# Will this change to a Trainium2 kernel pass its check?

The kernel runs 3 model parts in a row (lintf, moonenc, read2) on the 8 cores of one Trainium2 chip. It is written with Tile and Bass and kept as a source tree under src/, which a build step joins into one file. The check builds it, runs it in the instruction-level simulator with the race detector on, and compares the outputs with a reference. The source before the change passes.

## The change

~~~diff
--- a/src/lintf/program.py
+++ b/src/lintf/program.py
@@ -66,7 +66,8 @@
     start(K)
     spin(4, 15)
     heads(K, spin)
-    spin(5, 12)
+    fill.window(K, WINDOWS[0])
+    spin(4, 3)
     merge.sums(K)
     spin(5, 10)
     merge.normed(K)
@@ -75,7 +76,8 @@
     tables(K)
     moonenc.prepare(K)
     K.act.preload_act_table(AF.Gelu_apprx_tanh)
-    spin(4, 15)
+    spin(4, 12)
+    fill.wait_all(K, K.pe, WINDOWS[0].stop)
     mlp.up(K, 0)
     mlp.up(K, 1)
     for i in (0, 1):
@@ -92,7 +94,7 @@
     K.act.preload_act_table(AF.Exp)
     mlp.bias(K)
     mlp.total(K, 0)
-    fill.window(K, WINDOWS[0])
+    fill.window(K, WINDOWS[1])
     for p in (1, 2, 3):
         mlp.total(K, p)
     mlp.result(K)
--- a/src/moonenc/program.py
+++ b/src/moonenc/program.py
@@ -19,7 +19,7 @@
     K.pool.sem_inc(T.vec, 1)
     for e in (K.pe, K.act, K.dve):
         e.wait_ge(T.vec, 6)
-    fill.wait_all(K, K.pe, WINDOWS[0].stop)
+    fill.wait_all(K, K.pe, WINDOWS[1].stop)
     for l in range(2):
         x = M.x0
         if l == 0:
@@ -34,7 +34,7 @@
             late.window(K, LC.LATE_WINDOWS[0])
             spin(4, 2)
         else:
-            fill.window(K, WINDOWS[2])
+            fill.window(K, WINDOWS[3])
             spin(4, 1)
         normed.turned(K, M.hT, C.GAIN + 2 * l, 0, T.peA, T.acA, T.dvA, l * C.PE_A, l * C.AC_A, l * C.DV_A, rows=3)
         spin(4, 2)
@@ -42,26 +42,26 @@
         project.turn_by_position(K, l)
         if l == 0:
             late.window(K, LC.LATE_WINDOWS[1])
-            spin(0, 6)
+            spin(0, 3)
             late.send(K, 0)
             late.wait_all(K, K.pe, LC.LATE_WINDOWS[1].stop)
         else:
             fill.free(K)
-            fill.window(K, WINDOWS[3])
-            fill.wait_all(K, K.pe, WINDOWS[3].stop)
+            fill.window(K, WINDOWS[4])
+            fill.wait_all(K, K.pe, WINDOWS[4].stop)
             K.pe.wait_ge(T.acC, C.AC_C)
         attend.run(K, l)
         if l == 0:
             late.window(K, LC.LATE_WINDOWS[2])
-            fill.window(K, WINDOWS[1])
-            mlp.merge(K, l, lambda: (late.window(K, LC.LATE_WINDOWS[3]), spin(0, 5), fill.wait_all(K, K.pe, WINDOWS[1].stop)))
+            fill.window(K, WINDOWS[2])
+            mlp.merge(K, l, lambda: (late.window(K, LC.LATE_WINDOWS[3]), spin(0, 5), fill.wait_all(K, K.pe, WINDOWS[2].stop)))
             late.send(K, 1)
             late.wait_all(K, K.pe, 12)
         else:
             late.total(K, 1)
             spin(0, 3)
-            mlp.merge(K, l, lambda: (fill.window(K, WINDOWS[4]), spin(0, 2), K.pe.wait_ge(K.lm.y, 3)))
-            fill.wait_all(K, K.pe, WINDOWS[4].stop)
+            mlp.merge(K, l, lambda: (fill.window(K, WINDOWS[5]), spin(0, 3), K.pe.wait_ge(K.lm.y, 3)))
+            fill.wait_all(K, K.pe, WINDOWS[5].stop)
         mlp.hidden(K, l)
         mlp.second(K, l)
 
--- a/src/order.py
+++ b/src/order.py
@@ -1,15 +1,15 @@
 EARLY = ("l.g_a", "l.b_a", "l.g_m", "l.b_m", "l.b_mup", "m.g_a0", "m.g_m0", "m.g_a1", "m.g_m1")
 FIRST = (
     "l.x0", "l.x1", "l.x2", "l.x3", "l.b_k", "l.b_q", "l.b_v", "l.wk", "l.wq", "l.x4", "l.wv", "l.x5",
-    "l.b_o", "l.wo0", "l.wo1", "l.wu0", "l.wu1", "l.wd", "l.b_mdown", "m.b_dn",
+    "l.b_o", "l.wo0", "l.wo1", "l.wu0", "l.wu1", "l.wd", "r.tab0", "l.b_mdown", "m.b_dn",
 )
 OWN = ("l.xo", "m.cos", "m.sin")
 REST = (
     ("lm", "land_mix", 16), ("lm", "out_mix", 16), "m.up00", "m.up01", "m.b_up0",
-    ("lm", "land_h3", 16), ("lm", "out_h", 64), "r.tab0", "m.wq0", "m.wk0", "m.wv0",
-    ("lm", "land_p3", 16), ("lm", "out_p", 64), "m.wo0", "r.tab1",
+    ("lm", "land_h3", 16), ("lm", "out_h", 64), "r.tab1", "m.wq0", "m.wk0", "m.wv0",
+    ("lm", "land_p3", 16), ("lm", "out_p", 64), "m.wo0", "r.tab2",
     ("mm", "land_qkv0", 16), ("mm", "out_qkv0", 32), "m.dn00", "m.dn01", "m.wq1", "m.wk1", "m.wv1",
-    ("mm", "land_mix0", 16), ("mm", "out_mix0", 16), "r.tab2", "r.tab3",
+    ("mm", "land_mix0", 16), ("mm", "out_mix0", 16), "r.tab3",
     ("mm", "peC", 3), "m.wo1", ("mm", "peC", 8), "m.up10", "m.up11", "m.b_up1",
     ("mm", "land_qkv1", 16), ("mm", "out_qkv1", 32), "m.dn10", "m.dn11", "r.g_m", "r.g_out", "r.tab4",
     ("mm", "land_mix1", 16), ("mm", "out_mix1", 16), "r.gate", "r.up", "r.wd", "r.tab5",
--- a/src/read2/config.py
+++ b/src/read2/config.py
@@ -2,16 +2,17 @@
 KB, KP = 6, 96
 GROUPS, TILES = 6, 8
 HALF = 288
-SLOT = (1, 2, 3, 0, 4, 5)
+SLOT = (2, 1, 3, 0, 4, 5)
 _WINDOWS = (
+    ((5, "act"), (6, "dve"), (5, "act"), (6, "dve")),
     ((5, "act"), (6, "dve"), (5, "act")),
-    ((2, "act"), (3, "dve"), (2, "act")),
+    ((2, "dve"),),
     ((5, "act"), (6, "act")),
-    ((5, "act"), (7, "act"), (6, "act"), (5, "dve"), (7, "dve"), (6, "dve")),
-    ((5, "act"), (7, "act"), (6, "act"), (5, "act")),
+    ((5, "act"), (7, "act"), (6, "act"), (5, "dve"), (7, "dve")),
+    ((5, "act"), (7, "act")),
     ((5, "act"), (7, "act"), (6, "act"), (4, "dve"), (5, "dve"), (7, "dve")),
     ((6, "act"), (7, "dve"), (6, "act")),
-    ((6, "act"), (7, "act"), (4, "dve")),
+    ((6, "act"), (7, "act"), (4, "dve"), (5, "dve")),
 )
 _BLOCKS = [(g, b) for g in range(6) for b in range(4)]
 UNITS = _BLOCKS[:12] + [(0, 4), (1, 4), (2, 4)] + _BLOCKS[12:16] + [(3, 4)] + _BLOCKS[16:20] + [(4, 4)] + _BLOCKS[20:] + [(5, 4)]
--- a/src/read2/program.py
+++ b/src/read2/program.py
@@ -6,16 +6,16 @@
         warm.spin(K.pe, K.c.ident, banks.bank(K.pairs, 3), count)
     K.dve.wait_ge(K.mm.dvC, 15)
     mlp.enter(K)
-    fill.window(K, WINDOWS[5])
+    fill.window(K, WINDOWS[6])
     spin(3)
     mlp.hidden(K)
     spin(4)
     mlp.partial(K)
-    fill.window(K, WINDOWS[6])
+    fill.window(K, WINDOWS[7])
     mlp.residual(K)
     spin(5)
     mlp.total(K)
-    fill.window(K, WINDOWS[7])
+    fill.window(K, WINDOWS[8])
     spin(5)
 def leave(K):
     readout.run(K)
~~~

## Review

The change adds a fill window before merge.sums, raises the index of every existing WINDOWS use by one, changes SLOT from (1,2,3,0,4,5) to (2,1,3,0,4,5), and moves the loads r.tab0, r.tab1 and r.tab2 earlier in src/order.py. Question: which lines in src/ use SLOT, WINDOWS, LATE_WINDOWS, UNITS or the names r.tab?

~~~text
$ grep -rnE 'SLOT|WINDOWS|UNITS|r\.tab|"tab|fill\.' src
src/schedule.py:51:    both = [K.c.ident, K.r.h2A, K.r.rmsA, K.r.tab, K.r.tabT, K.r.tab4, *K.pairs]
src/schedule.py:66:        fill.wait_all(K, K.pool, len(FILL))
src/common/arena.py:8:_lay([("const", 6656), ("turnw", 37440), ("table", 55296), ("read", 13120),
src/order.py:9:    ("lm", "land_h3", 16), ("lm", "out_h", 64), "r.tab0", "m.wq0", "m.wk0", "m.wv0",
src/order.py:10:    ("lm", "land_p3", 16), ("lm", "out_p", 64), "m.wo0", "r.tab1",
src/order.py:12:    ("mm", "land_mix0", 16), ("mm", "out_mix0", 16), "r.tab2", "r.tab3",
src/order.py:14:    ("mm", "land_qkv1", 16), ("mm", "out_qkv1", 32), "m.dn10", "m.dn11", "r.g_m", "r.g_out", "r.tab4",
src/order.py:15:    ("mm", "land_mix1", 16), ("mm", "out_mix1", 16), "r.gate", "r.up", "r.wd", "r.tab5",
src/moonenc/program.py:7:from src.read2.config import WINDOWS
src/moonenc/program.py:22:    fill.wait_all(K, K.pe, WINDOWS[0].stop)
src/moonenc/program.py:34:            late.window(K, LC.LATE_WINDOWS[0])
src/moonenc/program.py:37:            fill.window(K, WINDOWS[2])
src/moonenc/program.py:44:            late.window(K, LC.LATE_WINDOWS[1])
src/moonenc/program.py:47:            late.wait_all(K, K.pe, LC.LATE_WINDOWS[1].stop)
src/moonenc/program.py:49:            fill.free(K)
src/moonenc/program.py:50:            fill.window(K, WINDOWS[3])
src/moonenc/program.py:51:            fill.wait_all(K, K.pe, WINDOWS[3].stop)
src/moonenc/program.py:55:            late.window(K, LC.LATE_WINDOWS[2])
src/moonenc/program.py:56:            fill.window(K, WINDOWS[1])
src/moonenc/program.py:57:            mlp.merge(K, l, lambda: (late.window(K, LC.LATE_WINDOWS[3]), spin(0, 5), fill.wait_all(K, K.pe, WINDOWS[1].stop)))
src/moonenc/program.py:63:            mlp.merge(K, l, lambda: (fill.window(K, WINDOWS[4]), spin(0, 2), K.pe.wait_ge(K.lm.y, 3)))
src/moonenc/program.py:64:            fill.wait_all(K, K.pe, WINDOWS[4].stop)
src/read2/config.py:5:SLOT = (1, 2, 3, 0, 4, 5)
src/read2/config.py:6:_WINDOWS = (
src/read2/config.py:17:UNITS = _BLOCKS[:12] + [(0, 4), (1, 4), (2, 4)] + _BLOCKS[12:16] + [(3, 4)] + _BLOCKS[16:20] + [(4, 4)] + _BLOCKS[20:] + [(5, 4)]
src/read2/config.py:18:FILL = sum(_WINDOWS, ())
src/read2/config.py:19:_ENDS = [sum(map(len, _WINDOWS[: n + 1])) for n in range(len(_WINDOWS))]
src/read2/config.py:20:WINDOWS = [range(end - len(w), end) for w, end in zip(_WINDOWS, _ENDS)]
src/read2/readout.py:25:            mm.chain(pe, out[n], [(R.h2T[:, b, :], R.tabT[:, C.SLOT[g], b, n * 512 : (n + 1) * 512])], start=b == 0, stop=False)
src/read2/plan.py:17:        self.tab = Zone(nc, "table", "r").put("tab", [P, GROUPS * TILES, D], BF)
src/read2/plan.py:19:        self.tabT = Zone(nc, "mlp", "r", span=span).put("tabT", [P, GROUPS, 4, 1024], BF)
src/read2/plan.py:21:        self.tab4 = z.put("tab4", [P, GROUPS, 512], BF)
src/read2/fill.py:17:        g, b = C.UNITS[u]
src/read2/fill.py:21:        load = N[f"r.tab{g}"]
src/read2/fill.py:34:        g, b = C.UNITS[u]
src/read2/fill.py:36:        dst, src = (R.tabT[:, C.SLOT[g], b, :], src) if b < 4 else (R.tab4[:, g, :], src[:, :512])
src/read2/loads.py:5:    table = ins["table"].rearrange("(v p) c -> p v c", p=P)
src/read2/loads.py:15:        out[f"r.tab{g}"] = R.tab[:, tiles, :], table[:, tiles, :]
src/read2/program.py:3:from src.read2.config import WINDOWS
src/read2/program.py:9:    fill.window(K, WINDOWS[5])
(47 lines in all)
~~~

The grep showed SLOT used at src/read2/fill.py line 36 and src/read2/readout.py line 25, and the load number of r.tab looked up at fill.py line 21. Question: in src/read2/fill.py, which semaphores, banks and waits do window, wait_all and free use, per unit?

~~~text
$ cat -n src/read2/fill.py | sed -n '1,70p'
1	from src.common import banks, gaps, mm
2	from src.common.names import AF, P
3	from src.common.stream import RING
4	from src.read2 import config as C
5	from src.order import N
6	def wait_all(K, engine, units):
7	    engine.wait_ge(K.rm.fd, gaps.count(C.FILL, units, "dve"))
8	    engine.wait_ge(K.rm.fa, gaps.count(C.FILL, units, "act"))
9	def free(K):
10	    K.pool.wait_ge(K.lm.out_b, 16 * 2)
11	    K.pool.sem_inc(K.mm.vec, 1)
12	    for e in (K.act, K.dve):
13	        e.wait_ge(K.mm.vec, 7)
14	def turns(K, units):
15	    pe, R = K.pe, K.r
16	    for u in units:
17	        g, b = C.UNITS[u]
18	        for w in gaps.before(C.FILL, u):
19	            by = C.FILL[w][1]
20	            pe.wait_ge(K.rm.fd if by == "dve" else K.rm.fa, gaps.count(C.FILL, w + 1, by))
21	        load = N[f"r.tab{g}"]
22	        pe.wait_ge(K.ring[load % RING], 16 * (load // RING + 1))
23	        out = banks.half(K.pairs, C.FILL[u][0])
24	        if b < 4:
25	            pairs = [(out[:, t * P : (t + 1) * P], R.tab[:, g * C.TILES + t, b * P : (b + 1) * P]) for t in range(C.TILES)]
26	        else:
27	            pairs = [(out[64 * (t // 4) : 64 * (t // 4) + 64, (t % 4) * P : (t % 4 + 1) * P], R.tab[:, g * C.TILES + t, 512:]) for t in range(C.TILES)]
28	        mm.turn(pe, K.c.ident, pairs).then_inc(K.rm.fp, 1)
29	def out(K, units, engine):
30	    R = K.r
31	    for u in units:
32	        if C.FILL[u][1] != engine:
33	            continue
34	        g, b = C.UNITS[u]
35	        src = banks.half(K.pairs, C.FILL[u][0])
36	        dst, src = (R.tabT[:, C.SLOT[g], b, :], src) if b < 4 else (R.tab4[:, g, :], src[:, :512])
37	        if engine == "dve":
38	            K.dve.wait_ge(K.rm.fp, u + 1)
39	            K.dve.tensor_copy(dst, src).then_inc(K.rm.fd, 1)
40	        else:
41	            K.act.wait_ge(K.rm.fp, u + 1)
42	            K.act.activation(dst, src, AF.Copy).then_inc(K.rm.fa, 1)
43	def window(K, units):
44	    turns(K, units)
45	    out(K, units, "act")
46	    out(K, units, "dve")
~~~

The grep showed the tabT zone at src/read2/plan.py line 19 with a span argument and tab4 at line 21. Question: where in src/read2/plan.py is tabT placed in memory, and what span does the plan give it?

~~~text
$ cat -n src/read2/plan.py | sed -n '1,70p'
1	from src.common.arena import ZONES, Zone
2	from src.common.names import BF, F32, P
3	from src.read2.config import D, GROUPS, HID, KB, KP, OWN, TILES
4	class Plan:
5	    READOUT = ("stA", "pkA", "finA", "h2T", "pr", "pT", "o", "pack", "raw", "nm", "al", "gs", "stat", "cf", "cs", "small", "wide", "mixer", "fin")
6	    def __init__(self, nc, y):
7	        z = Zone(nc, "read", "r")
8	        self.gu = z.put("gu", [KP, KB, 2 * HID], BF)
9	        self.wd = z.put("wd", [KP, 2, D], BF)
10	        self.gain = z.put("gain", [OWN, 2, D], BF)
11	        self.h1A = z.put("h1A", [P, D], BF)
12	        self.ptA = z.put("ptA", [P, D], BF)
13	        self.h2A = z.put("h2A", [P, D], BF)
14	        self.rsA = z.put("rsA", [P, 2], F32)
15	        self.rmsA = z.put("rmsA", [P, 1], F32)
16	        self.stA = z.put("stA", [OWN, 8, 2], F32)
17	        self.tab = Zone(nc, "table", "r").put("tab", [P, GROUPS * TILES, D], BF)
18	        span = sum(ZONES[n][1] for n in ("mlp", "qkv", "x", "norm"))
19	        self.tabT = Zone(nc, "mlp", "r", span=span).put("tabT", [P, GROUPS, 4, 1024], BF)
20	        z = Zone(nc, "wo", "r")
21	        self.tab4 = z.put("tab4", [P, GROUPS, 512], BF)
22	        self.pkA = z.put("pkA", [P, D], BF)
23	        self.finA = z.put("finA", [P, D], BF)
24	        self.y = y[:OWN]
25	        z = Zone(nc, "turnw", "r")
26	        self.h1 = z.put("h1", [OWN, D], BF)
27	        self.hT = z.put("hT", [KP, KB, P], BF)
28	        self.th = z.put("th", [P, HID], F32)
29	        self.hid = z.put("hid", [P, HID], BF)
30	        self.hidT = z.put("hidT", [KP, 2, P], BF)
31	        self.part = z.put("part", [P, D], BF)
32	        self.h2 = z.put("h2", [OWN, D], BF)
33	        self.h2T = z.put("h2T", [P, 5, P], BF)
34	        self.pr = z.put("pr", [P, 2, 1024], BF)
35	        self.pT = z.put("pT", [P, 2, TILES, P], BF)
36	        self.o = z.put("o", [P, 2, D // 2], F32)
37	        self.pack = z.put("pack", [P, D], BF)
38	        self.st = z.put("st", [OWN, 2, 6], F32)
39	        self.mv = z.put("mv", [OWN, 2], F32)
40	        self.ms = z.put("ms", [OWN, 1], F32)
41	        self.rstd = z.put("rstd", [OWN, 1], F32)
42	        self.rs = z.put("rs", [OWN, 2], F32)
43	        self.raw = z.put("raw", [P, 8], F32)
44	        self.nm = z.put("nm", [P, 8], F32)
45	        self.al = z.put("al", [P, 8], F32)
46	        self.gs = z.put("gs", [P, 8], F32)
47	        self.stat = z.put("stat", [P, 2], F32)
48	        self.cf = z.put("cf", [OWN, 8], F32)
49	        self.cs = z.put("cs", [OWN, 8], F32)
50	        self.small = z.put("small", [OWN, 8], F32)
51	        self.wide = z.put("wide", [OWN, 8, OWN], BF)
52	        self.mixer = z.put("mixer", [P, OWN], BF)
53	        self.fin = z.put("fin", [OWN, D], BF)
54	NAMES = ("pe", "ac", "dv", "po", "fp", "fd", "fa", "sc", "mx", "ex", "tn", "ev", "va", "tot", "acc", "peC", "acC", "dvC", "sent")
55	LANDS = ("h1", "rs", "pt0", "pt1", "h2", "rms", "st", "pk0", "pk1", "fin", "y0", "y1")
56	class Marks:
57	    def __init__(self, tc):
58	        for n in NAMES:
59	            setattr(self, n, tc.alloc_semaphore("r_" + n))
60	        for n in LANDS:
61	            setattr(self, "land_" + n, tc.alloc_semaphore("r_land_" + n, fresh=True))
~~~

The grep showed that src/common/arena.py line 8 lays regions named const, turnw, table and read. Question: what offsets and sizes does src/common/arena.py give each region, and how does span work there?

~~~text
$ cat -n src/common/arena.py | sed -n '1,70p'
1	ZONES = {}
2	BASE = 16512
3	def _lay(sizes):
4	    at = BASE
5	    for name, size in sizes:
6	        ZONES[name] = (at, size)
7	        at += size
8	_lay([("const", 6656), ("turnw", 37440), ("table", 55296), ("read", 13120),
9	      ("wo", 16384), ("mlp", 16384), ("qkv", 8192), ("x", 12288), ("norm", 12288), ("hid", 6144), ("keep", 28256)])
10	END = max(a + n for a, n in ZONES.values())
11	class Zone:
12	    def __init__(self, nc, zone, layer, span=None):
13	        self.nc, self.layer, (self.start, self.size) = nc, layer, ZONES[zone]
14	        self.size = span or self.size
15	        self.at = 0
16	    def put(self, name, shape, dtype, at=None):
17	        at = self.at if at is None else at
18	        n = 1
19	        for d in shape[1:]:
20	            n *= d
21	        n *= 4 if "32" in str(dtype) else 2
22	        assert at % 32 == 0 and at + n <= self.size, (name, at, n, self.size)
23	        self.at = at + (n + 31) // 32 * 32
24	        return self.nc.alloc_sbuf_tensor_at(f"{self.layer}_{name}", list(shape), dtype, offset=self.start + at)
~~~

The diff changes src/lintf/program.py at lines 66 to 95, where fill.window now stands before merge.sums. Question: what is the whole order of calls in src/lintf/program.py around the moved window and spins?

~~~text
$ cat -n src/lintf/program.py | sed -n '1,80p'
1	from src.common import banks, exchange, warm
2	from src.common.names import AF
3	from src.lintf import merge, mix, mlp, norm1, project
4	from src.moonenc import program as moonenc
5	from src.moonenc.project import tables
6	from src.read2 import fill
7	from src.read2.config import WINDOWS
8	def start(K):
9	    K.c.make(K.pool, K.made)
10	    K.pool.memset(K.l.va[:], 1.0).then_inc(K.made, 1)
11	    K.pool.memset(K.l.state[:], 0.0).then_inc(K.made, 1)
12	    exchange.credit(K.pool, K.lm.ready, K.lm.out_ready)
13	    K.c.picker(K.nc, K.made)
14	    K.pe.wait_ge(K.made, 3)
15	def heads(K, spin):
16	    norm1.rows(K)
17	    norm1.turns(K, 0)
18	    norm1.columns(K)
19	    spin(4, 3)
20	    norm1.turns(K, 1)
21	    merge.columns(K)
22	    spin(4, 2)
23	    norm1.turns(K, 2)
24	    spin(4, 5)
25	    norm1.out(K, 0, K.act, range(6))
26	    project.sums(K, 0, "kqv")
27	    project.elu_act(K, 0)
28	    project.elu_dve(K, 0, "k")
29	    for i in range(3, 6):
30	        norm1.turns(K, i)
31	    spin(7, 3)
32	    norm1.out(K, 1, K.dve, range(4, 8))
33	    norm1.out(K, 1, K.act, range(4))
34	    project.v_out(K, 0)
35	    project.elu_dve(K, 0, "q")
36	    def between():
37	        mix.turned_k(K, 0)
38	        mix.scores(K, 0)
39	    project.sums(K, 1, "kq", between)
40	    for h in range(2):
41	        mix.masked(K, 0, h)
42	    project.elu_act(K, 1)
43	    mix.states(K, 0)
44	    project.sums(K, 1, "v")
45	    project.v_out(K, 1)
46	    for s in "kq":
47	        project.elu_dve(K, 1, s)
48	    mix.scores(K, 1)
49	    mix.turned_k(K, 1)
50	    mix.outputs(K, 0)
51	    for h in range(2):
52	        mix.masked(K, 1, h)
53	    mix.states(K, 1)
54	    mix.divided(K, 0)
55	    spin(7, 1)
56	    mix.outputs(K, 1)
57	    mix.divided(K, 1)
58	    mix.turned(K, 0)
59	    merge.residual(K)
60	    spin(5, 2)
61	    mix.turned(K, 1)
62	    mix.send(K)
63	def run(K):
64	    def spin(bank, count):
65	        warm.spin(K.pe, K.c.ident, banks.bank(K.pairs, bank), count)
66	    start(K)
67	    spin(4, 15)
68	    heads(K, spin)
69	    spin(5, 12)
70	    merge.sums(K)
71	    spin(5, 10)
72	    merge.normed(K)
73	    merge.turned(K)
74	    merge.spread(K)
75	    tables(K)
76	    moonenc.prepare(K)
77	    K.act.preload_act_table(AF.Gelu_apprx_tanh)
78	    spin(4, 15)
79	    mlp.up(K, 0)
80	    mlp.up(K, 1)
~~~

Hazards to open: tabT in config slot 2 written during lintf, bank halves 5 and 6 shared with other work, rm.fd and rm.fa counts, and engine order at the moved window. In arena.py the zones mlp, qkv, x and norm follow each other. Question: which tensors does src/lintf put into which zones?

~~~text
$ grep -rnE 'Zone\(|ZONES|\.put\(' src/lintf
src/lintf/plan.py:6:            return Zone(nc, name, "l")
src/lintf/plan.py:7:        self.x = zone("x").put("x", [P, 6, 1024], BF)
src/lintf/plan.py:8:        self.xh = zone("hid").put("xh", [P, 3, 1024], BF)
src/lintf/plan.py:9:        self.hT = zone("norm").put("hT", [P, 8, 768], BF)
src/lintf/plan.py:11:        self.wq, self.wk, self.wv = (z.put(n, [P, 8, P], BF) for n in ("wq", "wk", "wv"))
src/lintf/plan.py:12:        self.wo = zone("wo").put("wo", [P, 8, 1024], BF)
src/lintf/plan.py:14:        self.wd = z.put("wd", [P, 4, 1024], BF)
src/lintf/plan.py:15:        self.wu = z.put("wu", [P, 8, 512], BF)
src/lintf/plan.py:16:        self.h2A = zone("x").put("h2A", [P, 6144], BF)
src/lintf/plan.py:17:        self.got = zone("norm").put("got", [P, 6, 1024], BF)
src/lintf/plan.py:18:        self.hid = zone("hid").put("hid", [P, 4, 768], BF)
src/lintf/plan.py:19:        self.part = zone("wo").put("part", [P, 6, 1024], BF)
src/lintf/plan.py:21:        self.qT = z.put("qT", [P, 768], BF)
src/lintf/plan.py:22:        self.kT = z.put("kT", [P, 768], BF)
src/lintf/plan.py:23:        self.e = z.put("e", [P, 2, 384], F32)
src/lintf/plan.py:24:        self.xh2 = z.put("xh2", [96, 1024], BF, at=3072)
src/lintf/plan.py:26:        self.ktok = z.put("ktok", [P, 5, P], BF)
src/lintf/plan.py:27:        self.va = z.put("va", [P, 6, 2, 65], BF)
src/lintf/plan.py:28:        self.A = z.put("A", [P, 2, 6, P], BF)
src/lintf/plan.py:29:        self.state = z.put("state", [P, 5, 130], BF)
src/lintf/plan.py:30:        self.mix = z.put("mix", [P, 6, P], BF)
src/lintf/plan.py:31:        self.mixT = z.put("mixT", [P, 8, 6, 16], BF)
src/lintf/plan.py:32:        self.mixA = z.put("mixA", [P, 8, 96], BF)
src/lintf/plan.py:33:        self.xo = z.put("xo", [97, 1024], BF)
src/lintf/plan.py:34:        self.h2 = z.put("h2", [P, 6, 8, 16], BF)
src/lintf/plan.py:36:        self.x2 = z.put("x2", [96, 1024], F32)
src/lintf/plan.py:37:        self.y = z.put("y", [96, 1024], BF)
src/lintf/plan.py:38:        self.st = z.put("st", [P, 2, 2, 6], F32)
src/lintf/plan.py:39:        self.mv = z.put("mv", [P, 6, 2], F32)
src/lintf/plan.py:40:        self.rstd = z.put("rstd", [P, 6], F32)
src/lintf/plan.py:41:        self.nmr = z.put("nmr", [P, 3], F32)
src/lintf/plan.py:42:        self.den = z.put("den", [P, 6, 2], F32)
~~~

In fill.py, turns uses gaps.before at line 18 and gaps.count at line 20. Question: what do the lines of src/common/gaps.py say of these helpers?

~~~text
$ grep -rnE . src/common/gaps.py
1:def count(table, units, engine):
2:    return sum(e == engine for _, e in table[:units])
3:def before(table, u):
4:    return [w for w in range(u) if table[w][0] == table[u][0]][-1:]
~~~

Line 23 of fill.py uses banks.half, and the fill halves are named by numbers 2 to 7. Question: how does src/common/banks.py map these numbers to PSUM banks?

~~~text
$ grep -rnE . src/common/banks.py
1:from src.common.names import BF, F32, P
2:def place(nc):
3:    return [nc.alloc_psum_tensor(f"pair{k}", [P, 2, 512], F32) for k in range(4)]
4:def bank(pairs, k):
5:    return pairs[k // 2][:, k % 2, :]
6:def half(pairs, k):
7:    return pairs[k // 2][:, k % 2, :].bitcast(BF)
~~~

The lays showed slot 2 of tabT to be at 2 times 8192 = 16384 from the start of mlp, the size of mlp, so slot 2 is the qkv zone. Question: which lintf tensors lie in qkv, that is, what are the zones of lines 10, 13 and 20?

~~~text
$ cat -n src/lintf/plan.py | sed -n '1,75p'
1	from src.common.arena import Zone
2	from src.common.names import BF, F32, P
3	class Plan:
4	    def __init__(self, nc):
5	        def zone(name):
6	            return Zone(nc, name, "l")
7	        self.x = zone("x").put("x", [P, 6, 1024], BF)
8	        self.xh = zone("hid").put("xh", [P, 3, 1024], BF)
9	        self.hT = zone("norm").put("hT", [P, 8, 768], BF)
10	        z = zone("qkv")
11	        self.wq, self.wk, self.wv = (z.put(n, [P, 8, P], BF) for n in ("wq", "wk", "wv"))
12	        self.wo = zone("wo").put("wo", [P, 8, 1024], BF)
13	        z = zone("mlp")
14	        self.wd = z.put("wd", [P, 4, 1024], BF)
15	        self.wu = z.put("wu", [P, 8, 512], BF)
16	        self.h2A = zone("x").put("h2A", [P, 6144], BF)
17	        self.got = zone("norm").put("got", [P, 6, 1024], BF)
18	        self.hid = zone("hid").put("hid", [P, 4, 768], BF)
19	        self.part = zone("wo").put("part", [P, 6, 1024], BF)
20	        z = zone("keep")
21	        self.qT = z.put("qT", [P, 768], BF)
22	        self.kT = z.put("kT", [P, 768], BF)
23	        self.e = z.put("e", [P, 2, 384], F32)
24	        self.xh2 = z.put("xh2", [96, 1024], BF, at=3072)
25	        z.at = 6144
26	        self.ktok = z.put("ktok", [P, 5, P], BF)
27	        self.va = z.put("va", [P, 6, 2, 65], BF)
28	        self.A = z.put("A", [P, 2, 6, P], BF)
29	        self.state = z.put("state", [P, 5, 130], BF)
30	        self.mix = z.put("mix", [P, 6, P], BF)
31	        self.mixT = z.put("mixT", [P, 8, 6, 16], BF)
32	        self.mixA = z.put("mixA", [P, 8, 96], BF)
33	        self.xo = z.put("xo", [97, 1024], BF)
34	        self.h2 = z.put("h2", [P, 6, 8, 16], BF)
35	        z.at = 21696
36	        self.x2 = z.put("x2", [96, 1024], F32)
37	        self.y = z.put("y", [96, 1024], BF)
38	        self.st = z.put("st", [P, 2, 2, 6], F32)
39	        self.mv = z.put("mv", [P, 6, 2], F32)
40	        self.rstd = z.put("rstd", [P, 6], F32)
41	        self.nmr = z.put("nmr", [P, 3], F32)
42	        self.den = z.put("den", [P, 6, 2], F32)
43	NAMES = ("pe1", "ac1", "dv1", "po1", "pe2", "ac2", "dv2", "pe3", "ac3", "dv3", "po3", "up", "hid", "dn", "pd", "pa", "sm", "bp", "bd", "ba", "bs", "y", "ready", "out_ready", "out_mix", "out_h", "out_p", "out_b")
44	LANDS = ("mix", "h0", "h1", "h2", "h3", "p0", "p1", "p2", "p3", "b0", "b1")
45	class Marks:
46	    def __init__(self, tc):
47	        for n in NAMES:
48	            setattr(self, n, tc.alloc_semaphore("l_" + n, fresh=n == "ready"))
49	        for n in LANDS:
50	            setattr(self, "land_" + n, tc.alloc_semaphore("l_land_" + n, fresh=True))
~~~

W0 now stands after heads in src/lintf/program.py line 68, before merge.sums. Question: which engines and waits stand in src/lintf/merge.py on either side of the moved window after heads?

~~~text
$ cat -n src/lintf/merge.py | sed -n '1,80p'
1	from src.common import banks, exchange, mm, norm, vectors
2	from src.common.names import AF, OP
3	from src.common.stream import RING
4	from src.lintf import config as C
5	from src.lintf import mix
6	from src.moonenc import config as MC
7	from src.order import N
8	def residual(K):
9	    pe, L = K.pe, K.l
10	    pe.wait_ge(K.lm.ac2, mix.AC["states"][1])
11	    for n in ("xo", "b_o"):
12	        pe.wait_ge(K.ring[N["l." + n] % RING], 16 * (N["l." + n] // RING + 1))
13	    for n in range(2):
14	        mm.chain(pe, banks.bank(K.pairs, n)[:96, :], [(K.c.ident1[:], L.xo[:, 512 * n : 512 * n + 512])], stop=False)
15	def columns(K):
16	    pe, act, c = K.pe, K.act, K.c
17	    pe.wait_ge(K.vec, 2)
18	    for n in ("l.b_mup", "m.g_a0", "m.g_m0", "m.g_a1", "m.g_m1"):
19	        pe.wait_ge(K.ring[N[n] % RING], 16 * (N[n] // RING + 1))
20	    up, gains = banks.half(K.pairs, 6)[:, :8], banks.half(K.pairs, 7)[: MC.KP, :16]
21	    vectors.turn(pe, c, up, C.VEC_UP, 1, 512, 4)
22	    vectors.turn(pe, c, gains, MC.VEC, 4, MC.D, MC.KB).then_inc(K.vec, 1)
23	    act.wait_ge(K.vec, 3)
24	    vectors.out(act, c.cols[:, C.B_UP : C.B_UP + 4], up, 1, 4).then_inc(K.vec, 1)
25	    vectors.out(act, c.cols[: MC.KP, MC.GAIN : MC.GAIN + 16], gains, 4, MC.KB).then_inc(K.vec, 1)
26	def sums(K):
27	    pe, L, M = K.pe, K.l, K.lm
28	    pe.wait_ge(M.land_mix, 16)
29	    for n in ("wo0", "wo1"):
30	        pe.wait_ge(K.ring[N["l." + n] % RING], 16 * (N["l." + n] // RING + 1))
31	    for n in range(2):
32	        at = slice(512 * n, 512 * n + 512)
33	        mm.chain(pe, banks.bank(K.pairs, n)[:96, :], [(L.mixA[:, r, :], L.wo[:, r, at]) for r in range(8)], start=False).then_inc(M.pe3, 1)
34	def normed(K):
35	    dve, act, pool, L, M = K.dve, K.act, K.pool, K.l, K.lm
36	    half = [banks.bank(K.pairs, n)[:96, :] for n in range(2)]
37	    st, mv, rstd, nmr = L.st[:96, 0], L.mv[:96, 0], L.rstd[:96, 0:1], L.nmr[:96, 0:1]
38	    for n in range(2):
39	        dve.wait_ge(M.pe3, 1 + n)
40	        last = norm.moments(dve, st[:, n : n + 1], half[n], 512)
41	    last.then_inc(M.dv3, 1)
42	    dve.wait_ge(M.dv3, 1)
43	    dve.bn_aggr(mv, st).then_inc(M.dv3, 1)
44	    dve.wait_ge(M.dv3, 2)
45	    dve.tensor_scalar(mv[:, 1:2], mv[:, 1:2], C.EPS, None, OP.add).then_inc(M.dv3, 1)
46	    pool.wait_ge(M.dv3, 3)
47	    norm.inverse(pool, rstd, mv[:, 1:2], K.c.half[:96]).then_inc(M.po3, 1)
48	    dve.wait_ge(M.po3, 1)
49	    norm.minus(dve, nmr, mv[:, 0:1], rstd).then_inc(M.dv3, 1)
50	    norm.center(dve, L.xh2[:, :512], half[0], mv[:, 0:1], rstd).then_inc(M.dv3, 1)
51	    act.wait_ge(M.dv3, 4)
52	    norm.center_act(act, L.xh2[:, 512:], half[1], nmr, rstd).then_inc(M.ac3, 1)
53	def turned(K):
54	    pe, act, dve, L, M, c = K.pe, K.act, K.dve, K.l, K.lm, K.c.cols
55	    pe.wait_ge(M.dv3, 5)
56	    pe.wait_ge(M.ac3, 1)
57	    x = L.xh2[:].rearrange("p (c j) -> p j c", j=8)
58	    for n, blocks in enumerate((range(5), range(5, 8))):
59	        out = banks.half(K.pairs, 2 + n)
60	        mm.turn(pe, K.c.ident, [(out[:, (j % 5) * 96 : (j % 5 + 1) * 96], x[:, j, :]) for j in blocks]).then_inc(M.pe3, 1)
61	    dve.wait_ge(M.pe3, 3)
62	    act.wait_ge(M.pe3, 4)
63	    for j in range(8):
64	        src = banks.half(K.pairs, 2 + j // 5)[:, (j % 5) * 96 : (j % 5 + 1) * 96].rearrange("p (i r) -> p i r", r=16)
65	        gain, bias = c[:, C.G_M[j] : C.G_M[j] + 1], c[:, C.B_M[j] : C.B_M[j] + 1]
66	        if j < 5:
67	            dve.tensor_scalar(L.h2[:, :, j, :], src, gain, bias, OP.mult, OP.add).then_inc(M.dv3, 1)
68	        else:
69	            act.activation(L.h2[:, :, j, :], src, AF.Identity, scale=gain, bias=bias).then_inc(M.ac3, 1)
70	    act.wait_ge(M.dv3, 5)
71	    for n in range(2):
72	        act.activation(L.x2[:, 512 * n : 512 * n + 512], banks.bank(K.pairs, n)[:96, :], AF.Copy).then_inc(M.ac3, 1)
73	def spread(K):
74	    pool, L, M = K.pool, K.l, K.lm
75	    pool.wait_ge(M.dv3, 10)
76	    pool.wait_ge(M.ac3, 4)
77	    for p, (i, n) in enumerate(C.PIECES):
78	        dst = L.h2A[:, 1024 * i : 1024 * (i + n)].rearrange("p (s f) -> p s f", s=8)
79	        src = L.h2[:, i : i + n].rearrange("p i j r -> p (i j r)")
80	        exchange.gather(pool, dst, src, getattr(M, f"land_h{p}"), M.out_h, "R p f -> S p R f")
~~~

Open: spin(5,10) after merge.sums follows act copies of unit 2 out of bank 5. Question: what does src/common/warm.py write, and does it wait?

~~~text
$ grep -rnE . src/common/warm.py
1:from src.common.names import P
2:def spin(pe, ident, bank, count):
3:    out = bank.rearrange("p (n c) -> p n c", c=P)
4:    rhs = ident[:].unsqueeze(1).to_broadcast([P, 4, P])
5:    for _ in range(count):
6:        pe.matmul(out, ident[:], rhs, start=True, stop=True)
~~~

warm.py line 6 writes a whole bank without a wait, so spin(5,10) overwrites bank 5. The printed waits on fa at fill.py line 20 reach count 1 for unit 2. Question: what do turned and send in mix.py wait for, and could land_mix follow act's copy of unit 2?

~~~text
$ cat -n src/lintf/mix.py | sed -n '76,125p'
76	    dve.tensor_scalar(den, out[:, :, :, 64], 1e-6, None, OP.add).then_inc(M.dv2, 1)
77	    dve.wait_ge(M.dv2, 3 * g + 5)
78	    dve.reciprocal(den, den).then_inc(M.dv2, 1)
79	    dve.wait_ge(M.dv2, 3 * g + 6)
80	    mix = L.mix[:, tiles, :].rearrange("p i (h e) -> p i h e", h=2)
81	    dve.tensor_tensor(mix, out[:, :, :, 0:64], den.unsqueeze(3).to_broadcast([P, 3, 2, 64]), OP.mult).then_inc(M.dv2, 1)
82	def turned(K, g):
83	    pe, act, L, M = K.pe, K.act, K.l, K.lm
84	    pe.wait_ge(M.dv2, 3 * g + 7)
85	    out = banks.half(K.pairs, TURNED[g])
86	    mm.turn(pe, K.c.ident, [(out[:, n * P : (n + 1) * P], L.mix[:, 3 * g + n, :]) for n in range(3)]).then_inc(M.pe2, 1)
87	    act.wait_ge(M.pe2, PE["turned"][g])
88	    dst = L.mixT[:, :, 3 * g : 3 * g + 3, :].rearrange("p s i r -> p i s r")
89	    act.activation(dst, out[:, : 3 * P].rearrange("p (i s r) -> p i s r", i=3, r=16), AF.Copy).then_inc(M.ac2, 1)
90	def send(K):
91	    pool, L, M = K.pool, K.l, K.lm
92	    pool.wait_ge(M.ready, 16)
93	    pool.wait_ge(M.ac2, AC["turned"][1])
94	    exchange.scatter(pool, L.mixA[:], L.mixT[:].rearrange("p s i r -> p s (i r)"), M.land_mix, M.out_mix, "R p S f -> S p R f")
~~~

mix.send waits at lines 92 and 93 for ready and ac2, not for act's copy of unit 2, so land_mix does not follow that copy. The lines showed no wait on fa between the moved W0 and spin(5,10). Question: does the check report a race on bank 5 between act's copy of unit 2 and the spin?

## Verdict

1. The change puts W0 (units 0 to 3, banks 5, 6, 5, 6) before merge.sums, moves r.tab0 into FIRST, swaps SLOT for groups 0 and 1, and regroups later windows.
2. SBUF: slot 2 is the qkv zone (wq, wk, wv), read by project.sums earlier on pe; act and dve write after fp (fill.py 38, 41). Closed.
3. Bank 5 leaving W0: act copies unit 2 out of it (fill.py 42, fa 2). Before, program.py 69 and 71 spun in bank 5 with no fill reader. Now pe has waited only fa 1 and fd 1 (fill.py 20).
4. merge.sums waits land_mix and wo0, wo1; mix.send (92, 93) follows ready and ac2, not that copy.
5. spin(5,10) writes the whole bank (warm.py 3 to 6) without a wait; the added wait_all comes later. This weighs most: a data race on bank 5.

Forecast: data race.

## The check

~~~text
tile_stack_lintf_moonenc_read2.py: 41 modules, 1817 lines
E   concourse.bass_interp.WorkerRaceCondition: Worker process crashed during simulation: 1 (exit code 1), 2 (exit code 1), 3 (exit code 1), 4 (exit code 1), 5 (exit code 1), 6 (exit code 1), 7 (exit code 1), 8 (exit code 1)
E   Worker 1 raised bass_rust.PsumBankConflict: PSUM bank conflict (core 0): PE WRITE(pair2) and the earlier Activation READ(pair2) both use PSUM bank 5, partitions 0-31, and nothing orders them: the earlier instruction is Activation instruction #43 and engine PE is only synchronized with Activation instructions through #42. Two engines may not access one 2048-byte PSUM bank within the same 32-partition quadrant at the same time, reads included and whether or not their bytes overlap (here partitions 0-127 on Activation and 0-127 on PE): the bank is one single-ported RAM per partition and the hardware does not arbitrate. On trn2 the NEFF runs to completion and NRT reports TRAINIUM_NC_ERROR_TYPE_PSUM_COLLISION (NRT_EXEC_COMPLETED_WITH_ERR, code 1004), a colliding read can return corrupted data and a colliding Activation or DVE write is mostly dropped; measured for every pairing of a PE write, an Activation read or write and a DVE read or write in one block, clean across quadrants and across banks. Order the two with a semaphore wait, or put them on different banks. (neuron-cc's schedul
E   Prior Instruction I-880 : ACT Activation wait:S[r_fp]>=3 out=[dt.bfloat16@timed_kernel/r_tabT_181_set+10240:[[24576, 128], [1, 1024]]] in=[dt.bfloat16@pair2_set+1024:[[2048, 128], [1, 1024]], 0, 1, 0] func=ActivationFunctionType.Copy  update:S[r_fa]++1 layer=timed_kernel
E   Current Instruction I-907 :  PE Matmult out=[dt.float32@pair2_set+512:[[1024, 128], [1, 512]]] in=[dt.bfloat16@timed_kernel/c_ident_94_set:[[128, 128], [0, 4], [1, 128]], dt.bfloat16@timed_kernel/c_ident_94_set:[[128, 128], [1, 128]]] start_tensor_calc=True stop_tensor_calc=True tile_size=(128, 128) tile_position=(0, 0)  layer=timed_kernel
E   Prior READ AP: PhysicalAccessPattern(ap=[[2048, 128], [1, 1024]], offset=1024, dtype=dt.bfloat16, dynamic_ap_info=None, memref='pair2', memsetref='pair2_set', shape_register=None, bass_ap=None)
E   Current WRITE AP: PhysicalAccessPattern(ap=[[1024, 128], [1, 512]], offset=512, dtype=dt.float32, dynamic_ap_info=None, memref='pair2', memsetref='pair2_set', shape_register=None, bass_ap=None)
E   Prior Instruction Traceback:
E     File "test_sim_stack_lintf_moonenc_read2.py", line 1161, in test_tile_stack_lintf_moonenc_read2
E       _rtest()
E     File "test_sim_stack_lintf_moonenc_read2.py", line 867, in test_tile_stack_lintf_moonenc_read2
E       _ret = tile_stack_lintf_moonenc_read2_kernel(tc, ins, outs)
E     File "src/main.py:12, in tile_stack_lintf_moonenc_read2_kernel
E       schedule__run(tc, ins, outs)
E     File "src/schedule.py:63, in schedule__run
E       lintf_program__run(K)
E     File "src/lintf/program.py:69, in lintf_program__run
E       read2_fill__window(K, read2_config__WINDOWS[0])
E     File "src/read2/fill.py:45, in read2_fill__window
E       read2_fill__out(K, units, "act")
E     File "src/read2/fill.py:42, in read2_fill__out
E       K.act.activation(dst, src, common_names__AF.Copy).then_inc(K.rm.fa, 1)
E   Current Instruction Traceback:
E     File "test_sim_stack_lintf_moonenc_read2.py", line 1161, in test_tile_stack_lintf_moonenc_read2
E       _rtest()
E     File "test_sim_stack_lintf_moonenc_read2.py", line 867, in test_tile_stack_lintf_moonenc_read2
E       _ret = tile_stack_lintf_moonenc_read2_kernel(tc, ins, outs)
E     File "src/main.py:12, in tile_stack_lintf_moonenc_read2_kernel
E       schedule__run(tc, ins, outs)
E     File "src/schedule.py:63, in schedule__run
E       lintf_program__run(K)
E     File "src/lintf/program.py:72, in lintf_program__run
E       spin(5, 10)
E     File "src/lintf/program.py:65, in spin
E       common_warm__spin(K.pe, K.c.ident, common_banks__bank(K.pairs, bank), count)
E     File "src/common/warm.py:6, in common_warm__spin
E       pe.matmul(out, ident[:], rhs, start=True, stop=True)
E   (The other workers' errors are in this exception's `raised`, and on stderr.)
1 failed
~~~

## Finding the cause

The check named act's read of bank 5 at line 69 of src/lintf/program.py and the matmul of spin(5, 10) at line 72, so the answer is a race on bank 5. Question: what are the exact changed lines of run, and which spins follow on bank 4 before wait_all?

~~~text
$ cat -n src/lintf/program.py | sed -n '60,102p'
60	    spin(5, 2)
61	    mix.turned(K, 1)
62	    mix.send(K)
63	def run(K):
64	    def spin(bank, count):
65	        warm.spin(K.pe, K.c.ident, banks.bank(K.pairs, bank), count)
66	    start(K)
67	    spin(4, 15)
68	    heads(K, spin)
69	    fill.window(K, WINDOWS[0])
70	    spin(4, 3)
71	    merge.sums(K)
72	    spin(5, 10)
73	    merge.normed(K)
74	    merge.turned(K)
75	    merge.spread(K)
76	    tables(K)
77	    moonenc.prepare(K)
78	    K.act.preload_act_table(AF.Gelu_apprx_tanh)
79	    spin(4, 12)
80	    fill.wait_all(K, K.pe, WINDOWS[0].stop)
81	    mlp.up(K, 0)
82	    mlp.up(K, 1)
83	    for i in (0, 1):
84	        mlp.down(K, i)
85	    mlp.send(K, 0)
86	    mlp.up(K, 2)
87	    mlp.up(K, 3)
88	    for i in (2, 3):
89	        mlp.down(K, i)
90	    mlp.send(K, 1)
91	    for i in (4, 5):
92	        mlp.down(K, i)
93	        mlp.send(K, i - 2)
94	    K.act.preload_act_table(AF.Exp)
95	    mlp.bias(K)
96	    mlp.total(K, 0)
97	    fill.window(K, WINDOWS[1])
98	    for p in (1, 2, 3):
99	        mlp.total(K, p)
100	    mlp.result(K)
~~~

Left open before the check was bank 2 of unit 7 in W2 beside moonenc's merge. Question: do the lines of src/moonenc/mlp.py up to hidden use bank 2 or wait before it?

~~~text
$ cat -n src/moonenc/mlp.py | sed -n '1,70p'
1	from src.common import banks, mm, norm, warm
2	from src.common.names import AF, OP, P
3	from src.common.stream import RING
4	from src.moonenc import config as C
5	from src.moonenc import normed
6	from src.order import N
7	def wait_load(K, name):
8	    n = N["m." + name]
9	    K.pe.wait_ge(K.ring[n % RING], 16 * (n // RING + 1))
10	def in_two(K, n, *ready):
11	    pool, M, T = K.pool, K.m, K.mm
12	    hi, lo = M.xs[2 * n : 2 * n + 2]
13	    for semaphore, count in ready:
14	        pool.wait_ge(semaphore, count)
15	    pool.tensor_copy(hi[:], M.x[:]).then_inc(T.poC, 1)
16	    pool.wait_ge(T.poC, 2 + 2 * n)
17	    pool.tensor_tensor(lo[:], M.x[:], hi[:], OP.subtract).then_inc(T.poC, 1)
18	def opened(K, n):
19	    K.pe.wait_ge(K.mm.poC, 3 + 2 * n)
20	    return [(K.c.ident[: C.OWN, : C.OWN], x[:]) for x in K.m.xs[2 * n : 2 * n + 2]]
21	def merge(K, l, meanwhile):
22	    pe, act, dve, M, T = K.pe, K.act, K.dve, K.m, K.mm
23	    pe0, ac0, dv0 = l * C.PE_C, l * C.AC_C, l * C.DV_C
24	    acc = banks.bank(K.pairs, 1)[: C.OWN, : C.D]
25	    if l == 0:
26	        pe.wait_ge(K.lm.y, 1)
27	    mm.chain(pe, acc, [(K.c.ident[: C.OWN, : C.OWN], M.x0)] if l == 0 else opened(K, 1), stop=False)
28	    pe.wait_ge(T.land_mix[l], 16)
29	    x = M.mixA[:].rearrange("p s e -> p (s e)").rearrange("p (c b) -> p b c", b=4)
30	    for n in range(2):
31	        out = banks.half(K.pairs, 6 * n)
32	        mm.turn(pe, K.c.ident, [(out[: C.KP, b * C.OWN : (b + 1) * C.OWN], x[:, 2 * n + b, :]) for b in range(2)]).then_inc(T.peC, 1)
33	    for n, engine in enumerate((dve, act)):
34	        src, dst = banks.half(K.pairs, 6 * n)[: C.KP, : 2 * C.OWN], M.mT[:, 2 * n : 2 * n + 2, :].rearrange("p b t -> p (b t)")
35	        engine.wait_ge(T.peC, pe0 + n + 1)
36	        if n == 0:
37	            dve.tensor_copy(dst, src).then_inc(T.dvC, 1)
38	        else:
39	            act.activation(dst, src, AF.Copy).then_inc(T.acC, 1)
40	    wait_load(K, f"wo{l}")
41	    pe.wait_ge(T.dvC, dv0 + 1)
42	    pe.wait_ge(T.acC, ac0 + 1)
43	    mm.chain(pe, acc, [(M.mT[:, b, :], M.w["o"][:, b, :]) for b in range(C.KB)], start=False).then_inc(T.peC, 1)
44	    dve.wait_ge(T.peC, pe0 + 3)
45	    norm.moments(dve, M.st, acc, C.D).then_inc(T.dvC, 1)
46	    act.wait_ge(T.dvC, dv0 + 2)
47	    act.activation(M.x[:], acc, AF.Copy).then_inc(T.acC, 1)
48	    meanwhile()
49	    normed.rows(K, M.x[:], T.dvC, T.poC, l * C.PO_C, dv0 + 1, (T.acC, ac0 + 2))
50	    if l == 0:
51	        in_two(K, 0, (T.acC, ac0 + 2))
52	    normed.turned(K, M.hM, C.GAIN + 2 * l + 1, 1, T.peC, T.acC, T.dvC, pe0 + 3, ac0 + 2, dv0 + 1)
53	def hidden(K, l):
54	    pe, act, M, T = K.pe, K.act, K.m, K.mm
55	    for name in (f"up{l}0", f"up{l}1", f"b_up{l}"):
56	        wait_load(K, name)
57	    warm.spin(pe, K.c.ident, banks.bank(K.pairs, 6), 2)
58	    m = 0
59	    for g, count in enumerate(C.UP):
60	        acc = banks.bank(K.pairs, 4 + g)
61	        for n in range(count):
62	            for b in normed.ORDER:
63	                if m + n == 0:
64	                    normed.wait_block(K, b, T.acC, T.dvC, l * C.AC_C + 2, l * C.DV_C + 1)
65	                k = C.KP + (b == C.KB - 1)
66	                w = M.up[:k, b, :].rearrange("p (c m) -> p m c", m=C.HB)[:, m + n, :]
67	                out = acc[:, n * C.OWN : (n + 1) * C.OWN]
68	                last = pe.matmul(out, w, M.hM[:k, b, :], start=b == 0, stop=b == 3, skip_group_check=True)
69	        last.then_inc(T.peC, 1)
70	        act.wait_ge(T.peC, l * C.PE_C + 6 + g)
~~~

Bank 2 is also named at line 24 of src/moonenc/project.py as 2 + n. Question: which engine reads that bank after project.sums, and what waits follow it before attend and W2?

~~~text
$ cat -n src/moonenc/project.py | sed -n '1,80p'
1	from src.common import banks, exchange
2	from src.common.names import AF, OP
3	from src.common.stream import RING
4	from src.moonenc import config as C
5	from src.moonenc import normed
6	from src.order import N
7	def tables(K):
8	    pool, c, M = K.pool, K.c, K.mm
9	    for n in ("cos", "sin"):
10	        pool.wait_ge(K.ring[N["m." + n] % RING], 16 * (N["m." + n] // RING + 1))
11	    pool.tensor_scalar(c.turn[:, 0], c.turn_raw[:], C.SCALE, None, OP.mult).then_inc(M.vec, 1)
12	    pool.tensor_copy(c.turn[:, 1], c.turn_raw[:]).then_inc(M.vec, 1)
13	def scaled(K, l):
14	    pool, M, po, base = K.pool, K.m, K.mm.poA, l * C.PO_A
15	    pool.wait_ge(po, base + 1)
16	    pool.wait_ge(K.mm.vec, 2)
17	    pool.tensor_scalar(M.turn[:], K.c.turn[:], M.rstd[:], None, OP.mult).then_inc(po, 1)
18	    pool.tensor_scalar(M.rq[:], M.rstd[:], C.SCALE, None, OP.mult).then_inc(po, 1)
19	def sums(K, l):
20	    pe, M, T = K.pe, K.m, K.mm
21	    for n, name in enumerate("qkv"):
22	        load = N[f"m.w{name}{l}"]
23	        pe.wait_ge(K.ring[load % RING], 16 * (load // RING + 1))
24	        out = banks.bank(K.pairs, 2 + n)[: C.OWN, : C.D]
25	        for b in normed.ORDER:
26	            if n == 0:
27	                normed.wait_block(K, b, T.acA, T.dvA, l * C.AC_A, l * C.DV_A)
28	            last = pe.matmul(out, M.hT[:, b, :], M.w[name][:, b, :], start=b == 0, stop=b == 3)
29	        last.then_inc(T.peA, 1)
30	def turn_by_position(K, l):
31	    act, dve, pool, M, T = K.act, K.dve, K.pool, K.m, K.mm
32	    pe0, ac0, dv0 = l * C.PE_A, l * C.AC_A, l * C.DV_A
33	    qk = K.pairs[1][: C.OWN, :, : C.D].rearrange("p t (h e) -> p t h e", e=C.E)
34	    for e in (act, dve):
35	        e.wait_ge(T.poA, (l + 1) * C.PO_A)
36	    for n, factor in enumerate((M.rq, M.rstd)):
37	        act.wait_ge(T.peA, pe0 + 3 + n)
38	        act.activation(M.qkv[:, :, n, 32:], qk[:, n, :, 32:], AF.Copy, scale=factor[:]).then_inc(T.acA, 1)
39	    v = banks.bank(K.pairs, 4)[: C.OWN, : C.D].rearrange("p (h e) -> p h e", e=C.E)
40	    act.wait_ge(T.peA, pe0 + 5)
41	    act.activation(M.qkv[:, :, 2, :], v, AF.Copy, scale=M.rstd[:]).then_inc(T.acA, 1)
42	    out = getattr(T, f"out_qkv{l}")
43	    pool.wait_ge(T.acA, ac0 + 5)
44	    exchange.scatter(pool, M.qkvA[:, :, 104:], M.qkv[:, :, 2, :], T.land_v[l], out, "R (i r) S c -> S (R r) i c", r=16)
45	    src = qk[:, :, :, :32].rearrange("p t h (m two) -> p two t h m", two=2)
46	    dst = M.qkv[:, :, 0:2, :32].rearrange("p h t (m two) -> p two t h m", two=2)
47	    cos, sin = (M.turn[:, :, n, :].unsqueeze(2).to_broadcast([C.OWN, 2, 8, 16]) for n in range(2))
48	    dve.wait_ge(T.acA, ac0 + 4)
49	    for n, (part, table) in enumerate(((0, cos), (1, sin), (1, cos), (0, sin))):
50	        dve.tensor_tensor(M.tmp[:, n], src[:, part], table, OP.mult).then_inc(T.dvA, 1)
51	    for n, op in enumerate((OP.subtract, OP.add)):
52	        dve.wait_ge(T.dvA, dv0 + 8 + 2 * n)
53	        dve.tensor_tensor(dst[:, n], M.tmp[:, 2 * n], M.tmp[:, 2 * n + 1], op).then_inc(T.dvA, 1)
54	    pool.wait_ge(T.dvA, dv0 + 12)
55	    src = M.qkv[:, :, 0:2, :].rearrange("p h t e -> p h (t e)")
56	    exchange.scatter(pool, M.qkvA[:, :, :104], src, T.land_qkv[l], out, "R (i r) S c -> S (R r) i c", r=16)
~~~

Attention runs between project and W2. Question: what does src/moonenc/attend.py wait for on pe before W2, so that the readers of bank 2 are done?

~~~text
$ cat -n src/moonenc/attend.py | sed -n '1,80p'
1	from src.common import banks, exchange, mm, softmax, warm
2	from src.common.names import AF, OP, P
3	from src.moonenc import config as C
4	def heads(K, l):
5	    pe, act, dve, M, T = K.pe, K.act, K.dve, K.m, K.mm
6	    x, pe0 = M.qkvA, l * C.PE_B
7	    pe.wait_ge(T.land_qkv[l], 16)
8	    k0, k1, q0, q1 = (banks.half(K.pairs, n)[:52] for n in (4, 5, 7, 6))
9	    for out, tiles, cols in ((k0, range(3), slice(52, 104)), (k1, range(3, 6), slice(52, 104)), (q0, range(1), slice(0, 52)), (q1, range(1, 6), slice(0, 52))):
10	        pairs = [(out[:, n * P : (n + 1) * P], x[:, i, cols]) for n, i in enumerate(tiles)]
11	        mm.turn(pe, K.c.ident, pairs).then_inc(T.peB, 1)
12	    act.wait_ge(T.peB, pe0 + 2)
13	    act.activation(M.kT[:52, 384:], k1[:, :384], AF.Copy).then_inc(T.acB, 1)
14	    for n, (dst, src) in enumerate(((M.kT[:52, :384], k0[:, :384]), (M.qT[:52, :P], q0[:, :P]), (M.qT[:52, P:], q1[:, : 5 * P]))):
15	        dve.wait_ge(T.peB, pe0 + (1, 3, 4)[n])
16	        dve.tensor_copy(dst, src).then_inc(T.dvB, 1)
17	def moved(l, i):
18	    on_act = sum(t <= i for t in C.ON_ACT)
19	    return l * len(C.ON_ACT) + on_act, l * (6 - len(C.ON_ACT)) + i + 1 - on_act
20	def scores(K, l, i):
21	    pe, M, T = K.pe, K.m, K.mm
22	    if i < 2:
23	        pe.wait_ge(T.dvB, l * C.DV_B + 2 + i)
24	        pe.wait_ge(T.acB, l * C.AC_B + 1)
25	    if i >= 2:
26	        pe.wait_ge(T.ex, 6 * l + i - 1)
27	    for n in range(2):
28	        out = K.pairs[i % 2][:, n, :384]
29	        last = pe.matmul(out, M.qT[:, i * P : (i + 1) * P], M.kT[:, n * 384 : (n + 1) * 384], start=True, stop=True)
30	    last.then_inc(T.sc, 1)
31	def row_max(K, l, i):
32	    K.dve.wait_ge(K.mm.sc, 6 * l + i + 1)
33	    softmax.minus_max(K.dve, K.m.nm[:, i : i + 1], K.pairs[i % 2][:, :, :384]).then_inc(K.mm.mx, 1)
34	def weights(K, l, i):
35	    act, M, T = K.act, K.m, K.mm
36	    act.wait_ge(T.mx, 6 * l + i + 1)
37	    if i >= 2:
38	        act.wait_ge(T.tn, 6 * l + i - 1)
39	    pr = M.pr[:, i % 2, :].rearrange("p (n k) -> p n k", n=2)
40	    softmax.exps(act, pr, K.pairs[i % 2][:, :, :384], M.nm[:, i : i + 1], M.rs[:, i : i + 1]).then_inc(T.ex, 1)
41	def turned(K, l, i):
42	    pe, T = K.pe, K.mm
43	    pe.wait_ge(T.ex, 6 * l + i + 1)
44	    if i >= 2:
45	        a, d = moved(l, i - 2)
46	        pe.wait_ge(T.eva, a)
47	        pe.wait_ge(T.evd, d)
48	    out = banks.half(K.pairs, 4 + i % 2)
49	    pr = K.m.pr[:, i % 2, :]
50	    mm.turn(pe, K.c.ident, [(out[:, t * P : (t + 1) * P], pr[:, t * P : (t + 1) * P]) for t in range(6)]).then_inc(T.tn, 1)
51	def out_of_psum(K, l, i):
52	    T, src, dst = K.mm, banks.half(K.pairs, 4 + i % 2)[:, :768], K.m.pT[:, i % 2].rearrange("p t q -> p (t q)")
53	    engine = K.act if i in C.ON_ACT else K.dve
54	    engine.wait_ge(T.tn, 6 * l + i + 1)
55	    if i >= 2:
56	        engine.wait_ge(T.va, 6 * l + i - 1)
57	    if i in C.ON_ACT:
58	        K.act.activation(dst, src, AF.Copy).then_inc(T.eva, 1)
59	    else:
60	        K.dve.tensor_copy(dst, src).then_inc(T.evd, 1)
61	def values(K, l, i):
62	    pe, M, T = K.pe, K.m, K.mm
63	    a, d = moved(l, i)
64	    pe.wait_ge(T.eva, a)
65	    pe.wait_ge(T.evd, d)
66	    if i == 0:
67	        pe.wait_ge(T.land_v[l], 16)
68	    out = banks.bank(K.pairs, 6)[:, i * 52 : (i + 1) * 52]
69	    mm.chain(pe, out, [(M.pT[:, i % 2, t, :], M.qkvA[:, t, 104:156]) for t in range(6)]).then_inc(T.va, 1)
70	def divided(K, l):
71	    dve, pool, M, T = K.dve, K.pool, K.m, K.mm
72	    dve.wait_ge(T.ex, 6 * l + 6)
73	    dve.reciprocal(M.rs[:], M.rs[:]).then_inc(T.dvB, 1)
74	    dve.wait_ge(T.va, 6 * l + 6)
75	    dve.wait_ge(T.dvB, l * C.DV_B + 4)
76	    out = banks.bank(K.pairs, 6)[:, :312].rearrange("p (i e) -> p i e", e=52)
77	    dve.tensor_tensor(M.mix[:], out, M.rs[:].unsqueeze(2).to_broadcast([P, 6, 52]), OP.mult).then_inc(T.dvB, 1)
78	    pool.wait_ge(T.dvB, l * C.DV_B + 5)
79	    exchange.scatter(pool, M.mixA[:], M.mix[:], T.land_mix[l], getattr(T, f"out_mix{l}"), "R (S r) i e -> S (i r) R e", r=16)
80	def run(K, l):
~~~

Attend orders bank 2: turned(5) waits ex 6 at line 43, and W2's wait_all stands in meanwhile before normed.turned, so unit 7 is covered. In src/lintf/program.py, spin(4, 12) at line 79 writes bank 4 before wait_all. Question: does read2 use bank 5, which unit 29 in W8 now writes?

~~~text
$ grep -rnE 'banks\.(bank|half)|pairs\[|spin\(|wait_all' src/read2
src/read2/readout.py:7:    a, b = (banks.half(K.pairs, n) for n in (2, 3))
src/read2/readout.py:20:    out = [K.pairs[g % 2][:, n, :] for n in range(2)]
src/read2/readout.py:34:    softmax.minus_max(dve, raw, K.pairs[g % 2][:]).then_inc(T.mx, 1)
src/read2/readout.py:49:    softmax.exps(act, pr, K.pairs[g % 2][:], R.nm[:, g : g + 1], R.gs[:, g : g + 1], R.rmsA[:]).then_inc(T.ex, 1)
src/read2/readout.py:57:    out = banks.half(K.pairs, 4 + g % 2)
src/read2/readout.py:77:    out = K.pairs[0 if final else 3][:, :, : C.HALF]
src/read2/mlp.py:40:    turned = [banks.half(K.pairs, n)[: C.KP, :384] for n in range(2)]
src/read2/mlp.py:51:    acc = banks.bank(K.pairs, 2)
src/read2/mlp.py:63:    out = banks.half(K.pairs, 3)[: C.KP, :256]
src/read2/mlp.py:73:        acc = banks.bank(K.pairs, 4 + n)[:, : C.HALF]
src/read2/mlp.py:86:    R, z = K.r, K.pairs[0][: C.OWN, :, : C.HALF]
src/read2/mlp.py:93:    z = K.pairs[0][: C.OWN, :, : C.HALF]
src/read2/fill.py:6:def wait_all(K, engine, units):
src/read2/fill.py:23:        out = banks.half(K.pairs, C.FILL[u][0])
src/read2/fill.py:35:        src = banks.half(K.pairs, C.FILL[u][0])
src/read2/program.py:5:    def spin(count):
src/read2/program.py:6:        warm.spin(K.pe, K.c.ident, banks.bank(K.pairs, 3), count)
src/read2/program.py:10:    spin(3)
src/read2/program.py:12:    spin(4)
src/read2/program.py:16:    spin(5)
src/read2/program.py:19:    spin(5)
src/read2/combine.py:23:    out = banks.bank(K.pairs, 2)[:, : C.OWN]
src/read2/combine.py:33:        acc = banks.bank(K.pairs, n)[: C.OWN, : C.HALF]
~~~

The grep showed src/read2/mlp.py line 73 using banks 4 and 5, and unit 29 of W8 now adds bank 5 with dve. Question: which engines read banks 4 and 5 in partial, and does pe wait for those reads before W8?

~~~text
$ cat -n src/read2/mlp.py | sed -n '36,115p'
36	def hidden(K):
37	    pe, act, dve, R, T = K.pe, K.act, K.dve, K.r, K.rm
38	    x = R.h1A[:].rearrange("p (c b) -> p b c", b=C.KB)
39	    pe.wait_ge(T.land_h1, 16)
40	    turned = [banks.half(K.pairs, n)[: C.KP, :384] for n in range(2)]
41	    for n in range(2):
42	        mm.turn(pe, K.c.ident, [(turned[n][:, b * 128 : (b + 1) * 128], x[:, 3 * n + b, :]) for b in range(3)]).then_inc(T.pe, 1)
43	    dve.wait_ge(T.pe, 1)
44	    dve.tensor_copy(R.hT[:, 0:3, :].rearrange("p b t -> p (b t)"), turned[0]).then_inc(T.dv, 1)
45	    act.wait_ge(T.pe, 2)
46	    act.activation(R.hT[:, 3:6, :].rearrange("p b t -> p (b t)"), turned[1], AF.Copy).then_inc(T.ac, 1)
47	    for n in ("gate", "up"):
48	        wait_load(K, pe, n)
49	    pe.wait_ge(T.dv, 7)
50	    pe.wait_ge(T.ac, 1)
51	    acc = banks.bank(K.pairs, 2)
52	    mm.chain(pe, acc[:, : 2 * C.HID], [(R.hT[:, b, :], R.gu[:, b, :]) for b in range(C.KB)]).then_inc(T.pe, 1)
53	    for e in (act, dve):
54	        e.wait_ge(T.land_rs, 16)
55	    act.wait_ge(T.pe, 3)
56	    act.activation(R.th[:], acc[:, : C.HID], AF.Tanh, scale=R.rsA[:, 0:1]).then_inc(T.ac, 1)
57	    dve.wait_ge(T.ac, 2)
58	    dve.scalar_tensor_tensor(R.th[:], R.th[:], 1.0, acc[:, : C.HID], OP.add, OP.mult).then_inc(T.dv, 1)
59	    dve.wait_ge(T.dv, 8)
60	    dve.scalar_tensor_tensor(R.hid[:], R.th[:], R.rsA[:, 1:2], acc[:, C.HID : 2 * C.HID], OP.mult, OP.mult).then_inc(T.dv, 1)
61	def partial(K):
62	    pe, act, dve, pool, R, T = K.pe, K.act, K.dve, K.pool, K.r, K.rm
63	    out = banks.half(K.pairs, 3)[: C.KP, :256]
64	    hid = R.hid[:].rearrange("p (c m) -> p m c", m=2)
65	    pe.wait_ge(T.dv, 9)
66	    mm.turn(pe, K.c.ident, [(out[:, m * 128 : (m + 1) * 128], hid[:, m, :]) for m in range(2)]).then_inc(T.pe, 1)
67	    dve.wait_ge(T.pe, 4)
68	    dve.tensor_copy(R.hidT[:].rearrange("p m t -> p (m t)"), out).then_inc(T.dv, 1)
69	    wait_load(K, pe, "wd")
70	    pe.wait_ge(T.dv, 10)
71	    for n in range(2):
72	        at = slice(n * C.HALF, (n + 1) * C.HALF)
73	        acc = banks.bank(K.pairs, 4 + n)[:, : C.HALF]
74	        mm.chain(pe, acc, [(R.hidT[:, m, :], R.wd[:, m, at]) for m in range(2)]).then_inc(T.pe, 1)
75	        if n == 0:
76	            dve.wait_ge(T.pe, 5)
77	            dve.tensor_copy(R.part[:, at], acc).then_inc(T.dv, 1)
78	            pool.wait_ge(T.dv, 11)
79	        else:
80	            act.wait_ge(T.pe, 6)
81	            act.activation(R.part[:, at], acc, AF.Copy).then_inc(T.ac, 1)
82	            pool.wait_ge(T.ac, 3)
83	        mark = T.land_pt1 if n else T.land_pt0
84	        exchange.scatter(pool, R.ptA[:, at], R.part[:, at], mark, T.sent, "R (S r) c -> S (R r) c", r=C.OWN)
85	def residual(K):
86	    R, z = K.r, K.pairs[0][: C.OWN, :, : C.HALF]
87	    pe, one, cut = K.pe, K.c.ident[: C.OWN, : C.OWN], C.WIDE - C.HALF
88	    mm.chain(pe, z[:, 0, :], [(one, R.y[:, : C.HALF])], stop=False)
89	    mm.chain(pe, z[:, 1, :cut], [(one, R.y[:, C.HALF :])], stop=False)
90	    mm.chain(pe, z[:, 1, cut:], [(one, R.y[:, : C.EXTRA])], start=False, stop=False)
91	def total(K):
92	    pe, dve, pool, R, T = K.pe, K.dve, K.pool, K.r, K.rm
93	    z = K.pairs[0][: C.OWN, :, : C.HALF]
94	    for n in range(2):
95	        pe.wait_ge(T.land_pt1 if n else T.land_pt0, 16)
96	        mm.chain(pe, z[:, n, :], [(K.c.pick[:, 80 : 80 + C.OWN], R.ptA[:, n * C.HALF : (n + 1) * C.HALF])], start=False).then_inc(T.pe, 1)
97	    wait_load(K, dve, "g_out")
98	    for n in range(2):
99	        at = slice(n * C.HALF, (n + 1) * C.HALF)
100	        dve.wait_ge(T.pe, 7 + n)
101	        last = dve.tensor_tensor(R.h2[:, at], z[:, n, :], R.gain[:, 1, at], OP.mult)
102	    last.then_inc(T.dv, 1)
103	    pool.wait_ge(T.dv, 12)
104	    exchange.gather(pool, R.h2A[:], R.h2[:], T.land_h2, T.sent, "R r c -> S (R r) c")
105	    inverse_rms(K, z[:, 0, :], z[:, 1, :], 12)
106	    pool.wait_ge(T.po, 2)
107	    exchange.gather(pool, R.rmsA[:], R.rstd[:], T.land_rms, T.sent, "R r c -> S (R r) c")
~~~

Lines 80 to 84 and 95 of src/read2/mlp.py showed that act reads bank 5 before ac 3, that pool sends after it, and that pe waits land_pt1 in total, likely covering unit 29. Question: with the spin after merge.sums on bank 4, does the check pass?

The message names PE's matmul of spin(5, 10), src/lintf/program.py line 72, writing bank 5 against act's read of the same bank in instruction I-880, the copy of unit 2 at src/read2/fill.py line 42 (fp at least 3). In pe's order, window W0 at line 69 turns units 0 and 2 into bank 5 and before unit 2 waits for fa 1, not for fa 2 (fill.py line 20). spin(4, 3) and merge.sums follow; land_mix and the wo loads do not depend on that copy, and fill.wait_all stands at line 80, after the spin. The added fill.window(K, WINDOWS[0]) gave bank 5 a reader, while the old spin(5, 10) after merge.sums stayed in that bank. Bank 4 has no fill unit in W0, and a reader of it, masked(1, 0), is waited by outputs(1).

~~~diff
--- a/src/lintf/program.py
+++ b/src/lintf/program.py
@@ -69,7 +69,7 @@
     fill.window(K, WINDOWS[0])
     spin(4, 3)
     merge.sums(K)
-    spin(5, 10)
+    spin(4, 10)
     merge.normed(K)
     merge.turned(K)
     merge.spread(K)
~~~

The check likely passes: the spin after merge.sums now writes bank 4, which spin(4, 3) and spin(4, 12) also use, and the wait_all at line 80 orders banks 5 and 6 before mlp.up. What remains less certain is the other regrouped windows, of which bank 2 and bank 5 of read2 were followed.

~~~text
tile_stack_lintf_moonenc_read2.py: 41 modules, 1817 lines
Relative error of output 0 in the simulator: 3.095e-03
Relative error of output 1 in the simulator: 3.558e-03
Relative error of output 2 in the simulator: 9.160e-03
1 passed
~~~

## Why

The change puts fill.window(K, WINDOWS[0]) before merge.sums in src/lintf/program.py. Its unit 2 is turned into PSUM bank 5 by pe, and act copies it out to tabT (src/read2/fill.py, line 42), raising r_fa to 2. Before turning unit 2, pe waits for r_fa 1 (line 20); its wait for 2 is in fill.wait_all at line 80 of program.py. The unchanged spin(5, 10) at line 72 writes bank 5 ahead of that wait. The first check reported a PsumBankConflict between that copy and that spin's matmul. After the single edit to spin(4, 10), with the early window kept, the check passed.

In these runs, the spin after merge.sums failed in bank 5 while pe had not waited for act's last fill copy from it, and held in a bank with no fill copy outstanding.

Read before the verdict: src/read2/fill.py:1-70, src/read2/plan.py:1-70, src/common/arena.py:1-70, src/lintf/program.py:1-80, src/lintf/plan.py:1-75, src/lintf/merge.py:1-80, src/lintf/mix.py:76-125.
